# Will this change to a Trainium2 kernel pass its check?

The kernel runs 3 model parts in a row (ditxl, bertb, codegen350) on the 8 cores of one Trainium2 chip. It is written with Tile and Bass and kept as a source tree under src/, which a build step joins into one file. The check builds it, runs it in the instruction-level simulator with the race detector on, and compares the outputs with a reference. The source before the change passes.

## The change

~~~diff
--- a/src/bertb/config.py
+++ b/src/bertb/config.py
@@ -9,5 +9,5 @@
 B_V, B_O, G_A, B_A, B_DOWN, G_M, B_M, B_Q, B_K = 0, 6, 12, 18, 24, 30, 36, 42, 44
 C_GA, C_BA, C_UP, C_DOWN, ROWS = 46, 54, 62, 66, 74
 BROWS, WQKV, WO = 18, 20, 23
-WUP, WDN = (25, 26, 27, 28), (30, 31, 32, 33)
+WUP, WDN = (25, 26, 27, 28), (29, 30, 31, 32)
 
--- a/src/codegen350/config.py
+++ b/src/codegen350/config.py
@@ -5,5 +5,5 @@
 EPS = 1e-5
 PIECE = 24
 GROUP = 8
-KEYS = (34, 35, 24, 29)
+KEYS = (34, 35, 24, 33)
 
--- a/src/schedule.py
+++ b/src/schedule.py
@@ -75,14 +75,14 @@
     up.gelu(k, 1, 2, 3), up.gelu(k, 1, 3, 1), up.gelu(k, 1, 4, 2)
     ff.up(k), ff.residual(k)
     k.act.preload_act_table_set("natural_log_exp_and_others")
-    keys.turns(k, 3, (6, 7))
+    down.down(k, 1, 0, 2)
     ff.down(k)
-    keys.turned(k, k.pe, 5)
     ff.ln_start(k)
-    down.down(k, 1, 0, 2)
+    keys.turns(k, 3, (0, 3))
     ff.ln_end(k)
     cqkv.hand_over(k)
     k.pool.wait_ge(k.s.x_hand_c, exchange.RECV)
+    keys.turned(k, k.pe, 5)
     out.rows(k, 0)
     down.down(k, 1, 2, 7)
     rot.rotation(k, 5)
--- a/src/stream_order.py
+++ b/src/stream_order.py
@@ -18,11 +18,11 @@
     b.up(k, 2)
     wait(s.x_hand1, RECV)
     wait(s.op_pe, 10)
-    b.up(k, 3), g.keys(k, 3), b.down(k, 0)
+    b.up(k, 3), b.down(k, 0), b.down(k, 1)
     wait(s.x_bmix, RECV)
-    b.down(k, 1), b.down(k, 2)
+    b.down(k, 2)
     wait(s.rd_pe, 3)
-    b.down(k, 3), g.keys(k, 0)
+    b.down(k, 3), g.keys(k, 3), g.keys(k, 0)
     wait(s.bo_pe, 3)
     g.qkv(k)
     wait(s.up_pe, 10)
~~~

## Review

The diff changes the last of the four KEYS slots and the four WDN slots, and moves calls in src/schedule.py and src/stream_order.py. From src/stream_order.py: in what order do the weight streams load, and which waits stand ahead of each load?

~~~text
$ cat -n src/stream_order.py | sed -n '1,60p'
1	from src.bertb import load as b
2	from src.codegen350 import load as g
3	from src.common.exchange import RECV
4	from src.ditxl import load as d
5	def stream(k):
6	    s, wait = k.s, k.sp.wait_ge
7	    d.first(k)
8	    d.rows(k)
9	    d.second(k)
10	    b.rows(k)
11	    b.first(k)
12	    g.rows(k)
13	    g.keys(k, 2)
14	    wait(s.x_mix0, RECV)
15	    b.up(k, 0), b.up(k, 1)
16	    wait(s.at_pv, 2)
17	    wait(s.x_h2_02, RECV)
18	    b.up(k, 2)
19	    wait(s.x_hand1, RECV)
20	    wait(s.op_pe, 10)
21	    b.up(k, 3), g.keys(k, 3), b.down(k, 0)
22	    wait(s.x_bmix, RECV)
23	    b.down(k, 1), b.down(k, 2)
24	    wait(s.rd_pe, 3)
25	    b.down(k, 3), g.keys(k, 0)
26	    wait(s.bo_pe, 3)
27	    g.qkv(k)
28	    wait(s.up_pe, 10)
29	    g.keys(k, 1)
30	    wait(s.bu_pe, 3)
31	    g.ff(k, 0)
32	    wait(s.x_hand_c, RECV)
33	    wait(s.bd_pe, 2)
34	    for i in range(4):
35	        g.values(k, i)
36	    g.ff(k, 1), g.out(k)
37	    wait(s.late_v, 96)
~~~

The stream file shows that b.down 1 moves ahead of the x_bmix wait and keys 3 moves behind the rd_pe wait. From the names KEYS, WDN and WUP in the diff: where do these slots get used, and with which semaphores?

~~~text
$ grep -rnE 'KEYS|WDN|WUP|WQKV|\bWO\b|slot\(|rd_pe|op_pe|bu_pe|bd_pe|x_bmix' src
src/ditxl/down.py:11:            for i in (c.WDN, c.WDN + 1):
src/ditxl/down.py:48:    mm.then_inc(s.rd_pe, 1)
src/ditxl/down.py:49:    dve.wait_ge(s.rd_pe, 3 * u + p + 1)
src/ditxl/config.py:14:X, WM1, WK, WO, WM2, XO, WUP, WDN = (0, 1, 4, 5, 6, 7), 2, 8, 9, 11, 13, 15, 16
src/ditxl/up.py:9:        pe.wait_ge(k.ring[c.WUP % RING], 16 * (c.WUP // RING + 1))
src/ditxl/load.py:43:    issue(k, c.WO, [(t.d_wo[:, :5, :], wo[:, :5, :]), (t.d_wo[:, 5:, :], wo[:, 5:, :])])
src/ditxl/load.py:48:    issue(k, c.WUP, [(t.d_wup[:], kp(g("w_up"))), (t.d_wdn[:, :4, :], kp(wdn[0:512, :])), (t.d_wdn[:64, 4, :], wdn[512:576, :])])
src/ditxl/oproj.py:24:    last.then_inc(s.op_pe, 1)
src/ditxl/oproj.py:25:    dve.wait_ge(s.op_pe, PE * u + 1)
src/ditxl/oproj.py:29:        for i in (c.WO, c.WO + 1):
src/ditxl/oproj.py:37:        last.then_inc(s.op_pe, 1)
src/ditxl/oproj.py:38:        dve.wait_ge(s.op_pe, PE * u + 2 + g)
src/ditxl/oproj.py:46:    return Norm(t.d_r[:, u], t.d_rb[:, u], t.d_c[:, u], t.d_sq[:, u], t.d_rstd[:, u], t.d_t[:, u], t.eps6[:], c.D, STATS[u], (s.op_pe, s.op_dve, s.op_act), base)
src/common/attn.py:7:def slot(k, a, r):
src/common/attn.py:22:    ps = slot(k, a, r)
src/common/attn.py:30:    dve.reduce_max(a.nmax[:, h * n + i : h * n + i + 1], slot(k, a, r)[:, : 128 * n], axis=AX.X, negate=True).then_inc(s.at_max, 1)
src/common/attn.py:44:    ps = slot(k, a, r)
src/common/attn.py:55:    out, ps = a.qT[h][a.aug : a.aug + 1, first:last], slot(k, a, r)[a.aug : a.aug + 1, first:last]
src/common/attn.py:72:    ps = slot(k, a, r)
src/common/attn.py:80:    act.activation(a.pT[:, h, i, :], slot(k, a, r)[:, : 128 * n], ACT.Exp, scale=a.scale).then_inc(s.at_exp, 1)
src/common/sems.py:4:    "x_mix0 x_mix1 op_pe op_dve op_act x_h2_00 x_h2_01 x_h2_02 x_h2_10 x_h2_11 x_h2_12 up_pe up_act dn_pe dn_dve "
src/common/sems.py:5:    "x_ff_00 x_ff_01 x_ff_02 x_ff_10 x_ff_11 x_ff_12 rd_pe rd_dve "
src/common/sems.py:9:    "rows_b rows_u bc_pe bc_dve bf_dve x_hand0 x_hand1 bq_pe bq_act bq_dve x_bmix bo_pe bo_dve bo_act bu_pe bu_act bd_pe bd_dve bd_act br_pe br_act x_y1_0"
src/plan.py:34:C_WQKV, _ = c.wqkv(FIRST_AT)
src/plan.py:39:PLAN += C_WQKV + ROWS + B_ACTS + B_FIRST + C_ACTS + K0 + K1 + K2 + K3
src/stream_order.py:20:    wait(s.op_pe, 10)
src/stream_order.py:22:    wait(s.x_bmix, RECV)
src/stream_order.py:24:    wait(s.rd_pe, 3)
src/stream_order.py:30:    wait(s.bu_pe, 3)
src/stream_order.py:33:    wait(s.bd_pe, 2)
src/bertb/ff.py:21:                n = c.WUP[m // 6]
src/bertb/ff.py:28:        last.then_inc(s.bu_pe, 1)
src/bertb/ff.py:29:        act.wait_ge(s.bu_pe, q + 1)
src/bertb/ff.py:40:            n = c.WDN[n]
src/bertb/ff.py:48:                last.then_inc(s.bd_pe, 1)
src/bertb/ff.py:51:        dve.wait_ge(s.bd_pe, g + 1)
src/bertb/ff.py:57:    return Norm(t.b_r[:], t.b_rb[:], t.b_c[:], t.b_sq[:], t.b_rstd[:], t.b_t[:], t.eps5[:], c.D, STATS, (s.bd_pe, s.bd_dve, s.bd_act), {"pe": 2, "dve": 1, "act": 0})
src/bertb/config.py:11:BROWS, WQKV, WO = 18, 20, 23
src/bertb/config.py:12:WUP, WDN = (25, 26, 27, 28), (30, 31, 32, 33)
src/bertb/load.py:21:    issue(k, c.WO, [(t.b_wo[:], g("w_o").rearrange("(k p) n -> p k n", p=128))])
(49 lines in all)
~~~

Slot numbers are batch indexes: src/ditxl/up.py line 9 waits on ring[n % RING] for 16 * (n // RING + 1), and src/bertb/ff.py lines 21 and 40 read WUP and WDN. From k.ring and RING: what is RING, and how does issue number and post a batch?

~~~text
$ grep -rnE 'RING\b|\bring\b|def issue|issue\(|weights\(|KEYS|K[0-3]\b' src
src/ditxl/down.py:3:from src.common.stream import RING
src/ditxl/down.py:12:                pe.wait_ge(k.ring[i % RING], 16 * (i // RING + 1))
src/ditxl/stats.py:3:from src.common.stream import RING
src/ditxl/stats.py:8:    dve.wait_ge(k.ring[i % RING], 16 * (i // RING + 1))
src/ditxl/mod.py:4:from src.common.stream import RING
src/ditxl/mod.py:25:    pe.wait_ge(k.ring[load % RING], 16 * (load // RING + 1))
src/ditxl/mod.py:31:    pe.wait_ge(k.ring[load % RING], 16 * (load // RING + 1))
src/ditxl/own.py:2:from src.common.stream import RING
src/ditxl/own.py:8:        pe.wait_ge(k.ring[i % RING], 16 * (i // RING + 1))
src/ditxl/up.py:3:from src.common.stream import RING
src/ditxl/up.py:9:        pe.wait_ge(k.ring[c.WUP % RING], 16 * (c.WUP // RING + 1))
src/ditxl/load.py:1:from src.common.stream import RING, issue, issue_by_rank
src/ditxl/load.py:11:    k.act.wait_ge(k.ring[x % RING], 16 * (x // RING + 1))
src/ditxl/load.py:35:    issue(k, c.X[0], [tile(0), tile(1), (t.d_wm1[:], wm[0:128, :one]), (t.d_wm1b[:], wm[128:144, :one]), tile(2), tile(3), tile(4), tile(5)])
src/ditxl/load.py:37:    issue(k, c.WK, [(t.d_wqkv[:, 1], g("w_k").rearrange("(k p) n -> p k n", p=128))])
src/ditxl/load.py:43:    issue(k, c.WO, [(t.d_wo[:, :5, :], wo[:, :5, :]), (t.d_wo[:, 5:, :], wo[:, 5:, :])])
src/ditxl/load.py:46:    issue(k, c.WM2, [(t.d_wm2[:], wm[0:128, one:]), (t.d_wm2b[:], wm[128:144, one:])])
src/ditxl/load.py:48:    issue(k, c.WUP, [(t.d_wup[:], kp(g("w_up"))), (t.d_wdn[:, :4, :], kp(wdn[0:512, :])), (t.d_wdn[:64, 4, :], wdn[512:576, :])])
src/ditxl/qkv.py:2:from src.common.stream import RING
src/ditxl/qkv.py:19:    pe.wait_ge(k.ring[c.WK % RING], 16 * (c.WK // RING + 1))
src/ditxl/oproj.py:4:from src.common.stream import RING
src/ditxl/oproj.py:30:            pe.wait_ge(k.ring[i % RING], 16 * (i // RING + 1))
src/common/stream.py:1:RING = 8
src/common/stream.py:2:NAMES = [f"stream{i}" for i in range(RING)]
src/common/stream.py:3:def issue(k, first, loads):
src/common/stream.py:5:        if i >= RING:
src/common/stream.py:6:            k.sp.wait_ge(k.ring[i % RING], 16 * (i // RING))
src/common/stream.py:7:        k.sp.dma_start(dst, src).then_inc(k.ring[i % RING], 16)
src/common/stream.py:8:def issue_by_rank(k, first, count, loads_of):
src/common/stream.py:10:        if i >= RING:
src/common/stream.py:11:            k.sp.wait_ge(k.ring[i % RING], 16 * (i // RING))
src/common/stream.py:14:            k.sp.dma_start(dst, src).then_inc(k.ring[i % RING], 16)
src/common/kernel.py:15:        self.ring = [getattr(self.s, n) for n in STREAM]
src/plan.py:18:K0, k0_end = c.key(k0_at, 0, "oproj")
src/plan.py:22:C_WEIGHTS, weights_end = c.weights(b_ff_at)
src/plan.py:30:K1, k1_end = c.key(k1_at, 1, "bup")
src/plan.py:36:K2, k3_at = c.key(k2_at, 2, "load")
src/plan.py:37:K3, end = c.key(k3_at, 3, "load")
src/plan.py:39:PLAN += C_WQKV + ROWS + B_ACTS + B_FIRST + C_ACTS + K0 + K1 + K2 + K3
src/bertb/ff.py:3:from src.common.stream import RING
(56 lines in all)
~~~

src/plan.py line 39 puts K0 to K3 in the memory plan beside C_ACTS. From that line: at which offsets are K0 to K3 placed, and which other stages' tiles are placed on the same bytes?

~~~text
$ cat -n src/plan.py | sed -n '1,60p'
1	from concourse import mybir
2	from src.common.arena import BASE, END, run
3	from src.bertb import plan as b
4	from src.codegen350 import plan as c
5	from src.ditxl import plan as d
6	BF, F32 = mybir.dt.bfloat16, mybir.dt.float32
7	f, z = "load", "cout"
8	CONST, at = run(
9	    0,
10	    ("ident", [128, 128], BF, f, z), ("ones", [128, 128], BF, f, z), ("ident_f", [128, 128], F32, f, z), ("eps6", [128, 1], F32, f, z), ("eps5", [128, 1], F32, f, z),
11	)
12	D_COLS, at = d.columns(at)
13	B_COLS, at = b.columns(at)
14	C_CONSTS, EARLY_AT = c.consts(at)
15	EARLY, MIDDLE_AT = d.early(EARLY_AT)
16	D_FF, b_ff_at = d.ff(EARLY_AT)
17	B_FF, k0_at = b.ff(b_ff_at)
18	K0, k0_end = c.key(k0_at, 0, "oproj")
19	B_ROUND0, round0_end = b.over_round0(EARLY_AT)
20	C_RECEIVED, received_end = c.received(round0_end)
21	C_WO, _ = c.wo(EARLY_AT)
22	C_WEIGHTS, weights_end = c.weights(b_ff_at)
23	MIDDLE, ROWS_AT = d.middle(MIDDLE_AT)
24	ff_at = MIDDLE_AT + 20736
25	B_OVER_WO, over_wo_end = b.over_wo(MIDDLE_AT)
26	V012, _ = c.values(MIDDLE_AT, 0, 1, 2)
27	V3, _ = c.values(b_ff_at + 18432, 3)
28	C_VALUES = C_RECEIVED + V012 + V3 + C_WO
29	B_OVER_UP, k1_at = b.over_up(ff_at)
30	K1, k1_end = c.key(k1_at, 1, "bup")
31	ROWS, FIRST_AT = d.rows(ROWS_AT)
32	B_ACTS, acts_end = b.acts(ROWS_AT)
33	B_FIRST, k2_at = b.first(FIRST_AT)
34	C_WQKV, _ = c.wqkv(FIRST_AT)
35	C_ACTS, c_acts_end = c.acts(FIRST_AT + 13824)
36	K2, k3_at = c.key(k2_at, 2, "load")
37	K3, end = c.key(k3_at, 3, "load")
38	PLAN = CONST + D_COLS + B_COLS + C_CONSTS + EARLY + D_FF + B_FF + C_VALUES + C_WEIGHTS + MIDDLE + B_ROUND0 + B_OVER_WO + B_OVER_UP
39	PLAN += C_WQKV + ROWS + B_ACTS + B_FIRST + C_ACTS + K0 + K1 + K2 + K3
40	FREE = END - BASE - end
41	assert received_end <= EARLY_AT + 2 * 6912 and k0_end <= MIDDLE_AT and weights_end <= k0_at and over_wo_end <= ff_at and k1_end <= ff_at + 10368
42	assert c_acts_end <= k2_at and acts_end <= FIRST_AT, (c_acts_end - k2_at, acts_end - FIRST_AT)
43	assert FREE >= 0, FREE
44	LOADED = {"late_f": {"c_wdn"}, "late_v": {"c_v0", "c_v1", "c_v2", "c_v3", "c_wo"}}
45	LATE = LOADED["late_f"] | LOADED["late_v"]
46	NEW = {"c_nmax", "c_mrow", "c_ps", "c_dd", "c_u", "c_mix", "c_part"}
47	SUM = {"c_part", "c_pr", "c_blk", "c_y", "ident"}
48	NOT_FIRST = {"c_sb", "c_hid"}
49	FIRST = {n for n, *_ in PLAN} - LATE - NEW - NOT_FIRST - SUM | {"ident"}
50	SCORES = NOT_FIRST | {"c_k0", "c_k1", "c_k2", "c_k3", "c_qbd", "c_hT", "c_wup", "c_nm", "b_cols", "ident", "d_pr1", "d_mod", "d_r", "d_y", "d_out"}
51	SECOND = NEW | LATE | {"c_sb", "c_nm", "c_p", "c_xm", "c_z", "c_v", "c_hid", "c_hrow", "c_fr", "c_bdn", "ones", "ident"}
~~~

RING is 8 (src/common/stream.py line 1), each ring load from batch 8 on waits for the previous one of its residue, and k3 is a private region after k2 in src/plan.py lines 36 and 37. From B_FF, B_OVER_UP and B_OVER_WO in lines 17 to 30: where exactly do bertb's w_down tiles lie?

~~~text
$ cat -n src/bertb/plan.py | sed -n '1,70p'
1	from concourse import mybir
2	from src.common.arena import run
3	from src.bertb.config import D, E, FF, HC, KC, L, NT, ROWS, T
4	BF, F32 = mybir.dt.bfloat16, mybir.dt.float32
5	def columns(at):
6	    return run(at, ("b_rows", [ROWS, 128], BF, "load", "qkv"), ("b_cols", [128, ROWS], F32, "qkv", "cout"), ("b_up", [HC, 128], BF, "load", "bup"))
7	UP, DN = [128, KC, 768], [128, 6, D]
8	def first(at):
9	    return run(
10	        at,
11	        ("b_wqkv", [128, 3, KC, 128], BF, "load", "bqkv"), ("b_wo", [128, KC, D], BF, "load", "boproj"), ("b_pT", [128, 2, NT, T], BF, "battn", "battn"),
12	        ("b_wup0", UP, BF, "load", "bup"), ("b_wup1", UP, BF, "load", "bup"),
13	    )
14	def ff(at):
15	    return run(at, ("b_wup2", UP, BF, "oproj", "bup"), ("b_wup3", UP, BF, "oproj", "bup"), ("b_wdn0", DN, BF, "oproj", "bdn"))
16	def over_round0(at):
17	    return run(at, ("b_wdn3", DN, BF, "bqkv", "bdn"))
18	def over_wo(at):
19	    return run(at, ("b_wdn1", DN, BF, "upc", "bdn"), ("b_wdn2", DN, BF, "upc", "bdn"), ("b_out", [L, D], BF, "bout", "bout"))
20	def over_up(at):
21	    return run(at, ("b_hid", [128, HC, L], BF, "bup", "bdn"), ("b_x1b", [128, KC, L], F32, "bup", "bdn"))
22	def acts(at):
23	    ch = [128, KC, L]
24	    return run(
25	        at,
26	        ("b_xa", [128, 8, KC, L], BF, "upc", "bqkv"),
27	        *((f"b_{n}{h}", [128, T], BF, "upc", "battn") for n in ("qT", "kT") for h in range(2)),
28	        ("b_vT", [128, T], BF, "bqkv", "bqkv"), ("b_vA", [128, NT, 2, E + 1], BF, "upc", "battn"),
29	        ("b_nmax", [128, 2 * NT], BF, "battn", "battn"), ("b_rec", [128, NT, 1], F32, "battn", "battn"),
30	        ("b_mix", [128, NT, 128], BF, "battn", "battn"), ("b_mr", [L, 8, 128], BF, "upc", "boproj"), ("b_mT", ch, BF, "boproj", "boproj"),
31	        ("b_xb", ch, F32, "bqkv", "boproj"), ("b_r", ch, F32, "boproj", "bdn"), ("b_rb", ch, BF, "boproj", "bdn"), ("b_c", ch, BF, "boproj", "bdn"),
32	        ("b_sq", ch, BF, "boproj", "bdn"), ("b_rstd", [128, L], F32, "boproj", "bdn"), ("b_t", ch, BF, "boproj", "bdn"),
33	        ("b_x1", ch, BF, "boproj", "bdn"), ("b_y", ch, BF, "bdn", "bout"),
34	    )
~~~

From b.down in src/stream_order.py lines 21 to 25: which tiles and batch numbers does each b.up and b.down load write?

~~~text
$ cat -n src/bertb/load.py | sed -n '1,50p'
1	from src.common.stream import issue, issue_by_rank
2	from src.bertb import config as c
3	ROW_DMAS = 11
4	def rows(k):
5	    t, sp = k.t, k.sp
6	    sp.wait_ge(k.s.su_pool, 9)
7	    for at, name, n in (
8	        (c.B_V, "bertb_b_v", 6), (c.B_O, "bertb_b_o", 6), (c.G_A, "bertb_g_a", 6), (c.B_A, "bertb_b_a", 6), (c.B_DOWN, "bertb_b_down", 6),
9	        (c.G_M, "bertb_g_m", 6), (c.B_M, "bertb_b_m", 6), (c.C_GA, "codegen350_g_a", 8), (c.C_BA, "codegen350_b_a", 8),
10	        (c.C_UP, "codegen350_b_up", 4), (c.C_DOWN, "codegen350_b_down", 8),
11	    ):
12	        sp.dma_start(t.b_rows[at : at + n, :], k.ins[name].rearrange("(n p) -> n p", p=128)).then_inc(k.s.rows_b, 16)
13	    sp.dma_start(t.b_up[:], k.ins["bertb_b_up"].rearrange("(n p) -> n p", p=128)).then_inc(k.s.rows_u, 16)
14	def first(k):
15	    t, g = k.t, lambda n: k.ins["bertb_" + n]
16	    def mine(rank):
17	        at = slice(128 * c.pair(rank), 128 * c.pair(rank) + 128)
18	        small = [(t.b_rows[i : i + 2, :64], g("b_" + n)[at].rearrange("(h e) -> h e", e=64)) for i, n in ((c.B_Q, "q"), (c.B_K, "k"))]
19	        return small + [(t.b_wqkv[:, i], g("w_" + n)[:, at].rearrange("(k p) n -> p k n", p=128)) for i, n in enumerate("qkv")]
20	    issue_by_rank(k, c.BROWS, 5, mine)
21	    issue(k, c.WO, [(t.b_wo[:], g("w_o").rearrange("(k p) n -> p k n", p=128))])
22	def cut(k, i):
23	    g = lambda n: k.ins["bertb_" + n].rearrange("(k p) n -> p k n", p=128)
24	    t = k.t
25	    up, dn = (t.b_wup0, t.b_wup1, t.b_wup2, t.b_wup3)[i], (t.b_wdn0, t.b_wdn1, t.b_wdn2, t.b_wdn3)[i]
26	    return (up[:], g("w_up")[:, :, 768 * i : 768 * i + 768]), (dn[:], g("w_down")[:, 6 * i : 6 * i + 6, :])
27	def up(k, i):
28	    issue(k, c.WUP[i], [cut(k, i)[0]])
29	def down(k, i):
30	    issue(k, c.WDN[i], [cut(k, i)[1]])
~~~

From EARLY, D_FF, MIDDLE and ROWS in src/plan.py lines 15 to 31: which ditxl tiles lie at EARLY_AT, MIDDLE_AT and ROWS_AT, and until which stage?

~~~text
$ cat -n src/ditxl/plan.py | sed -n '1,75p'
1	from concourse import mybir
2	from src.common.arena import run
3	from src.ditxl.config import D, E, KC, L, M1, M2, NT, ROWS, T
4	BF, F32 = mybir.dt.bfloat16, mybir.dt.float32
5	def columns(at):
6	    col = [128, KC]
7	    return run(
8	        at,
9	        ("d_rows", [ROWS, 128], BF, "load", "ln1"), ("d_cols", [128, ROWS], F32, "ln1", "cattn"), ("d_bm", [128, M2], F32, "ln1", "attn"),
10	        ("d_rows1", [M1, 128], BF, "load", "ln1"), ("d_b1", [128, M1], F32, "ln1", "ln1"), ("d_cond", [2, 128], BF, "load", "ln1"), ("d_cc", [128, 2], F32, "ln1", "ln1"),
11	        ("d_th", [128, 2], F32, "ln1", "ln1"), ("d_half", [128, 2], F32, "ln1", "ln1"), ("d_silu", [128, 2], BF, "ln1", "attn"),
12	        ("d_m1", [128, M1], F32, "ln1", "ln1"), ("d_m1r", [M1, 128], F32, "ln1", "ln1"),
13	        ("d_sh1", col, F32, "ln1", "qkv"), ("d_sc1", col, F32, "ln1", "qkv"),
14	        ("d_m2", [128, M2], F32, "qkv", "attn"), ("d_m2r", [M2, 128], F32, "qkv", "attn"),
15	        ("d_mod", [128, 4, KC], F32, "attn", "cattn"), ("d_mbo", col, F32, "attn", "oproj"), ("d_mbd", col, F32, "attn", "cattn"),
16	        ("d_st", [128, NT, 3, 6], F32, "ln1", "ln1"), ("d_mv", [128, NT, 2], F32, "ln1", "ln1"), ("d_rs", [128, NT], F32, "ln1", "ln1"),
17	        ("d_nmax", [128, 2 * NT], BF, "attn", "attn"), ("d_rec", [128, NT, 1], F32, "attn", "attn"),
18	    )
19	def early(at):
20	    x, at = run(at, ("d_x", [128, NT, D], BF, "load", "ln1"), ("d_xh", [128, 3, D], BF, "ln1", "ln1"))
21	    p, _ = run(x[0][3], ("d_pT", [128, 2, NT, T], BF, "attn", "attn"))
22	    qk, _ = run(x[0][3], ("d_qk", [128, NT, 288], BF, "qkv", "qkv"))
23	    xt, at = run(at, ("d_xT", [128, KC, T], BF, "ln1", "ln1"), ("d_wm1", [128, 128 * M1], BF, "load", "ln1"), ("d_wm1b", [16, 128 * M1], BF, "load", "ln1"))
24	    w, _ = run(xt[0][3], ("d_wm2", [128, 128 * M2], BF, "qkv", "attn"), ("d_wm2b", [16, 128 * M2], BF, "qkv", "attn"))
25	    rest, at = run(
26	        at,
27	        ("d_hT", [128, KC, T], BF, "ln1", "qkv"), ("d_wqkv", [128, 3, KC, 144], BF, "load", "qkv"),
28	        *((f"d_{n}T{h}", [128, T], BF, "load", "attn") for n in "qk" for h in range(2)), ("d_vA", [128, NT, 2, E + 1], BF, "load", "attn"),
29	    )
30	    return x + p + qk + xt + w + rest, at
31	def middle(at):
32	    return run(at, ("d_wo", [128, KC, D], BF, "load", "oproj"), ("d_wup", [128, KC, 576], BF, "load", "boproj"), ("d_wdn", [128, 5, D], BF, "load", "cqkv"))
33	def rows(at):
34	    ch, f = [128, 2, KC, L], "oproj"
35	    first, mid = run(
36	        at,
37	        ("d_mix", [128, NT, 144], BF, "attn", "attn"), ("d_mr", [L, 2, 8, 144], BF, "load", f), ("d_xo", [2 * L, D], BF, "load", f),
38	        ("d_xb", ch, F32, "attn", f), ("d_mT", ch, BF, f, f), ("d_rb", ch, BF, f, f), ("d_c", ch, BF, f, f),
39	        ("d_sq", ch, BF, f, f), ("d_rstd", [128, 2, L], F32, f, f), ("d_t", ch, BF, f, f),
40	    )
41	    blocks, _ = run(mid, ("d_m1a", [M1, 8, 128], F32, "load", "ln1"), ("d_m2a", [M2, 8, 128], F32, "load", "attn"))
42	    last, end = run(
43	        mid,
44	        ("d_h2", ch, BF, f, "upn"), ("d_out", [L, 2, D], BF, "upn", "cattn"), ("d_r", ch, F32, f, "cattn"), ("d_y", ch, BF, "dnc", "cattn"),
45	    )
46	    return first + blocks + last, end
47	def ff(at):
48	    every = [128, 8, KC, L]
49	    return run(
50	        at,
51	        ("d_h2a0", every, BF, "oproj", "upn"), ("d_pr0", every, BF, "oproj", "upn"), ("d_h2a1", every, BF, "oproj", "boproj"),
52	        ("d_hid", [128, 5, 384], BF, "upc", "cqkv"), ("d_part", every, BF, "dnc", "cattn"), ("d_pr1", every, BF, "oproj", "cattn"),
53	    )
~~~

b_wdn1 lies at MIDDLE_AT over d_wo, which is live to oproj; b_wdn3 lies at EARLY_AT; batches 29 to 33 follow the new issue order. Open: d_wo readers against op_pe 10, k3 reads, engine order, PSUM. From the src/schedule.py hunk: which calls stand around the moved turns, turned and down.down?

~~~text
$ cat -n src/schedule.py | sed -n '34,112p'
34	    oproj.send_mix(k)
35	    mod.second_total(k, 4)
36	    own.own_rows(k, 4)
37	    bqkv.columns(k, 4)
38	    warm(k, 6, 4)
39	    oproj.project(k, 0), oproj.ln2_start(k, 0), oproj.ln2_end(k, 0), oproj.send_h2(k, 0)
40	    oproj.project(k, 1)
41	    up.up(k, 0)
42	    oproj.ln2_start(k, 1)
43	    up.up(k, 1)
44	    oproj.ln2_end(k, 1), oproj.send_h2(k, 1)
45	    k.act.preload_act_table(ACT.Gelu_apprx_tanh)
46	    up.up(k, 2)
47	    bqkv.fixed(k)
48	    down.residual(k, 0)
49	    down.down(k, 0, 0, 6)
50	    down.down(k, 0, 6, 9)
51	    down.total(k, 0, 0), bqkv.hand_over(k, 0)
52	    down.total(k, 0, 1), bqkv.hand_over(k, 1)
53	    for m in range(2):
54	        up.late(k, m, m + 1), up.gelu(k, 1, m, m + 1)
55	    k.act.preload_act_table_set("natural_log_exp_and_others")
56	def bertb(k):
57	    bqkv.products(k), bqkv.empty(k)
58	    bheads.run(k, lambda: (down.total(k, 0, 2), boproj.residual(k)))
59	    boproj.send_mix(k, 8)
60	    up.late(k, 2, 3)
61	    k.pe.wait_ge(k.s.up_act, 6)
62	    up.late(k, 3, 1)
63	    k.pe.wait_ge(k.s.at_mix, 8)
64	    keys.turns(k, 0, (0, 4, 5))
65	    keys.turned(k, k.pe, 3)
66	    boproj.project(k)
67	    k.pe.wait_ge(k.s.up_act, 7)
68	    up.late(k, 4, 2, 0, 4)
69	    boproj.ln_start(k)
70	    up.late(k, 4, 2, 4)
71	    boproj.ln_end(k)
72	    warm(k, 0, 6)
73	    rot.ranks(k), rot.masks(k)
74	    k.act.preload_act_table(ACT.Gelu_apprx_tanh)
75	    up.gelu(k, 1, 2, 3), up.gelu(k, 1, 3, 1), up.gelu(k, 1, 4, 2)
76	    ff.up(k), ff.residual(k)
77	    k.act.preload_act_table_set("natural_log_exp_and_others")
78	    keys.turns(k, 3, (6, 7))
79	    ff.down(k)
80	    keys.turned(k, k.pe, 5)
81	    ff.ln_start(k)
82	    down.down(k, 1, 0, 2)
83	    ff.ln_end(k)
84	    cqkv.hand_over(k)
85	    k.pool.wait_ge(k.s.x_hand_c, exchange.RECV)
86	    out.rows(k, 0)
87	    down.down(k, 1, 2, 7)
88	    rot.rotation(k, 5)
89	    k.pe.wait_ge(k.s.bd_act, 5)
90	    k.pe.wait_ge(k.s.ro_act, 1)
91	    keys.turns(k, 5, (6, 7, 0))
92	    bout.rows(k, 3)
93	    keys.turned(k, k.pe, 8)
94	    down.residual(k, 1)
95	def codegen350(k):
96	    cqkv.ln_start(k)
97	    down.down(k, 1, 7, 8)
98	    cqkv.ln_end(k)
99	    k.pe.wait_ge(k.s.cl_act, 2)
100	    keys.turns(k, 8, (6, 7, 1))
101	    k.pe.wait_ge(k.s.cr_dve, rot.ROT)
102	    k.pe.wait_ge(k.s.ro_act, 2)
103	    keys.turned(k, k.pe, 11)
104	    cqkv.products(k)
105	    k.pe.wait_ge(k.s.br_act, 1)
106	    down.down(k, 1, 8, 9)
107	    keys.turns(k, 11, (6,))
108	def codegen350_scores(k):
109	    k.act.preload_act_table(ACT.Gelu_apprx_tanh)
110	    k.pe.wait_ge(k.s.dn_dve, 18)
111	    cff.up(k, 0, 2)
112	    keys.turned(k, k.pe, 12)
~~~

keys.turns 3 gets (0, 3) for (6, 7) and moves behind ff.ln_start, with keys.turned 5 behind cqkv.hand_over; down.down(1, 0, 2) now precedes ff.down. From ff.up, ff.down and ff.ln_start in lines 76 to 83: which PSUM banks do they take, who reads those, and how does ff.down walk WDN?

~~~text
$ cat -n src/bertb/ff.py | sed -n '1,70p'
1	from src.common.kernel import ACT, ALU
2	from src.common.norm_t import Norm, affine, center, copies, mean_pe, scaled, variance
3	from src.common.stream import RING
4	from src.bertb import config as c
5	UP, DOWN, STATS = (0, 3, 1), (4, 5), (6, 7)
6	PER = c.HC // 3
7	def up(k):
8	    t, s, pe, act = k.t, k.s, k.pe, k.act
9	    pe.wait_ge(s.rows_u, 16)
10	    at = lambda q, i: k.bank(UP[q])[:, c.L * i : c.L * i + c.L]
11	    for q in range(3):
12	        if q:
13	            pe.wait_ge(s.up_act, 7 + q)
14	        for i in range(PER):
15	            m = PER * q + i
16	            pe.matmul(at(q, i), t.b_up[:], t.ident[: c.HC, m : m + 1].to_broadcast([c.HC, c.L]), start=i == 0, stop=False, skip_group_check=True)
17	    for q in range(3):
18	        for i in range(PER):
19	            m = PER * q + i
20	            if m % 6 == 0:
21	                n = c.WUP[m // 6]
22	                w = (t.b_wup0, t.b_wup1, t.b_wup2, t.b_wup3)[m // 6]
23	                pe.wait_ge(k.ring[n % RING], 16 * (n // RING + 1))
24	            for j in range(c.KC):
25	                if m == 0:
26	                    pe.wait_ge(s.bo_dve, 7 + j)
27	                last = pe.matmul(at(q, i), w[:, j, 128 * (m % 6) : 128 * (m % 6) + 128], t.b_x1[:, j, :], start=False, stop=j == c.KC - 1, skip_group_check=True)
28	        last.then_inc(s.bu_pe, 1)
29	        act.wait_ge(s.bu_pe, q + 1)
30	        act.activation(t.b_hid[:, PER * q : PER * q + PER, :], k.bank(UP[q])[:, : PER * c.L].rearrange("p (m l) -> p m l", l=c.L), ACT.Gelu_apprx_tanh).then_inc(s.bu_act, 1)
31	def residual(k):
32	    t, s, dve = k.t, k.s, k.dve
33	    dve.wait_ge(s.bo_dve, 12)
34	    dve.tensor_tensor(t.b_x1b[:], t.b_x1[:], t.b_cols[:, c.B_DOWN : c.B_DOWN + 6].unsqueeze(2).to_broadcast([128, c.KC, c.L]), ALU.add).then_inc(s.bd_dve, 1)
35	def down(k):
36	    t, s, pe, dve = k.t, k.s, k.pe, k.dve
37	    for q in range(3):
38	        pe.wait_ge(s.bu_act, q + 1)
39	        for n in ((0, 1), (2,), (3,))[q]:
40	            n = c.WDN[n]
41	            pe.wait_ge(k.ring[n % RING], 16 * (n // RING + 1))
42	        for f in range(c.KC):
43	            out = k.bank(DOWN[f // 3])[:, c.L * (f % 3) : c.L * (f % 3) + c.L]
44	            for j in range(PER * q, PER * q + PER):
45	                w = (t.b_wdn0, t.b_wdn1, t.b_wdn2, t.b_wdn3)[j // 6]
46	                last = pe.matmul(out, w[:, j % 6, 128 * f : 128 * f + 128], t.b_hid[:, j, :], start=j == 0 and f % 3 == 0, stop=j == c.HC - 1, skip_group_check=True)
47	            if q == 2 and f % 3 == 2:
48	                last.then_inc(s.bd_pe, 1)
49	    dve.wait_ge(s.bd_dve, 1)
50	    for g in range(2):
51	        dve.wait_ge(s.bd_pe, g + 1)
52	        f = slice(3 * g, 3 * g + 3)
53	        out = k.bank(DOWN[g])[:, : 3 * c.L].rearrange("p (f l) -> p f l", l=c.L)
54	        dve.tensor_tensor(t.b_r[:, f, :], out, t.b_x1b[:, f, :], ALU.add).then_inc(s.bd_dve, 1)
55	def ln(k):
56	    t, s = k.t, k.s
57	    return Norm(t.b_r[:], t.b_rb[:], t.b_c[:], t.b_sq[:], t.b_rstd[:], t.b_t[:], t.eps5[:], c.D, STATS, (s.bd_pe, s.bd_dve, s.bd_act), {"pe": 2, "dve": 1, "act": 0})
58	def ln_start(k):
59	    m = ln(k)
60	    copies(k, m, 2), mean_pe(k, m, 2), center(k, m, 2)
61	def ln_end(k):
62	    m, t = ln(k), k.t
63	    variance(k, m, 2), scaled(k, m, 2), affine(k, m, 2, t.b_y[:], t.b_cols[:, c.G_M : c.G_M + 6], t.b_cols[:, c.B_M : c.B_M + 6])
~~~

From down.down(k, 1, 0, 2) in src/schedule.py line 82: which PSUM banks does it write, which counts guard its banks, and who increments dn_pe and dn_dve in what order?

~~~text
$ cat -n src/ditxl/down.py | sed -n '1,60p'
1	from src.common import exchange
2	from src.common.kernel import ALU
3	from src.common.stream import RING
4	from src.ditxl import config as c
5	BANKS = ((0, 4, 5), (1, 2, 3))
6	SUM_BANKS = ((6, 7, 6), (1, 2, 1))
7	def down(k, u, first, last_chunk):
8	    t, s, pe, dve = k.t, k.s, k.pe, k.dve
9	    if first == 0:
10	        if u == 0:
11	            for i in (c.WDN, c.WDN + 1):
12	                pe.wait_ge(k.ring[i % RING], 16 * (i // RING + 1))
13	            pe.wait_ge(s.op_act, 12)
14	        else:
15	            dve.wait_ge(s.sent_ff, 3 * exchange.SENT)
16	    for m in range(first, last_chunk):
17	        if m >= 3:
18	            pe.wait_ge(s.dn_dve, 9 * u + m - 2)
19	        ps = k.bank(BANKS[u][m % 3])[:, :384]
20	        for j, n in enumerate(c.CHUNKS):
21	            if m == 0:
22	                pe.wait_ge(s.up_act, 5 * u + j + 1)
23	            mm = pe.matmul(ps, t.d_wdn[:n, j, 128 * m : 128 * m + 128], t.d_hid[:n, j, :], start=j == 0, stop=j == 4)
24	        mm.then_inc(s.dn_pe, 1)
25	        dve.wait_ge(s.dn_pe, 9 * u + m + 1)
26	        dve.tensor_copy(t.d_part[:, :, m, :], ps.rearrange("p (s l) -> p s l", s=8)).then_inc(s.dn_dve, 1)
27	        if m % 3 == 2:
28	            p = m // 3
29	            k.pool.wait_ge(s.dn_dve, 9 * u + m + 1)
30	            f = slice(m - 2, m + 1)
31	            exchange.scatter(k, (t.d_pr0, t.d_pr1)[u][:, :, f, :], t.d_part[:, :, f, :], getattr(s, f"x_ff_{u}{p}"), "R p S m l -> S p R m l", s.sent_ff)
32	def residual(k, u):
33	    t, dve = k.t, k.dve
34	    dve.tensor_tensor(t.d_r[:, u], t.d_r[:, u], t.d_mbd[:].unsqueeze(2).to_broadcast([128, c.KC, c.L]), ALU.add).then_inc(k.s.rd_dve, 1)
35	def total(k, u, p):
36	    t, s, pe, dve = k.t, k.s, k.pe, k.dve
37	    ps = k.bank(SUM_BANKS[u][p])[:, : 3 * c.L]
38	    f = slice(3 * p, 3 * p + 3)
39	    pe.wait_ge(getattr(s, f"x_ff_{u}{p}"), exchange.RECV)
40	    if u == 0:
41	        pe.wait_ge(s.up_act, 5)
42	    else:
43	        pe.wait_ge(s.dn_dve, 18)
44	    if p == 2:
45	        pe.wait_ge(s.rd_dve, 10 * u + 4)
46	    for r in range(8):
47	        mm = pe.matmul(ps, t.ident[:], (t.d_pr0, t.d_pr1)[u][:, r, f, :], start=r == 0, stop=r == 7)
48	    mm.then_inc(s.rd_pe, 1)
49	    dve.wait_ge(s.rd_pe, 3 * u + p + 1)
50	    if p == 0:
51	        dve.wait_ge(s.rd_dve, 10 * u + 1)
52	    for m in range(3):
53	        j = 3 * p + m
54	        dve.scalar_tensor_tensor(t.d_y[:, u, j, :], ps[:, c.L * m : c.L * m + c.L], t.d_mod[:, 3, j : j + 1], t.d_r[:, u, j, :], ALU.mult, ALU.add).then_inc(s.rd_dve, 1)
~~~

From keys.turns and keys.turned in src/schedule.py lines 78 and 80: how do the functions in src/codegen350/keys.py take their banks, batch number, and count, and on which engine does each wait run?

~~~text
$ grep -rnE '[a-z]' src/codegen350/keys.py
1:from src.common.kernel import BF
2:from src.common.stream import RING
3:from src.codegen350 import config as c
4:GROUPS = c.B // c.GROUP
5:def tile(k, b):
6:    t = k.t
7:    return (t.c_k0, t.c_k1, t.c_k2, t.c_k3)[b // c.PIECE], b % c.PIECE
8:def key_t(k, b):
9:    v, i = tile(k, b)
10:    return v[:, i, :]
12:def turn(k, r, bank):
13:    s, pe, engine = k.s, k.pe, (k.act, k.dve)[r % 2]
14:    first = c.GROUP * ORDER[r]
15:    v, i = tile(k, first)
16:    if i == 0:
17:        n = c.KEYS[first // c.PIECE]
18:        pe.wait_ge(k.ring[n % RING], 16 * (n // RING + 1))
19:    ps = k.bank(bank, dt=BF)
20:    for b in range(c.GROUP):
21:        last = pe.transpose(ps[:, 128 * b : 128 * b + 128], v[:, i + b, :], k.t.ident[:])
22:    last.then_inc(s.ck_pe, 1)
23:    engine.wait_ge(s.ck_pe, r + 1)
24:    out, src = v[:, i : i + c.GROUP, :], ps.rearrange("p (b n) -> p b n", n=128)
25:    if engine is k.act:
26:        engine.copy(out, src).then_inc(s.ck_act, 1)
27:    else:
28:        engine.tensor_copy(out, src).then_inc(s.ck_dve, 1)
29:def turns(k, first, banks):
30:    for i, bank in enumerate(banks):
31:        turn(k, first + i, bank)
32:def turned(k, engine, n):
33:    engine.wait_ge(k.s.ck_act, (n + 1) // 2)
34:    engine.wait_ge(k.s.ck_dve, n // 2)
~~~

ff.up takes banks 0, 3, 1, and ACT's Gelu reads bank 1 after bu_pe 3; down.down(1, 0, 2) writes banks 1 and 2, and in the old order ff.down, with its wait for bu_act up to 3, stood ahead of it. Moved turns use banks 0 and 3; keys.turned 5 precedes chunk 2 on bank 3. Open: the bank 1 Gelu. Who increments up_act, who waits for bu_act, and how are banks allocated?

~~~text
$ grep -rnE 'up_act|bu_act|bu_pe|op_pe|def bank|psum|def gelu|^PE\b|^PE,' src
src/main.py:25:    with nc.psum_tensor("banks", [128, 4096], mybir.dt.float32) as psum:
src/main.py:26:        k = Kernel(tc, ins, outs, NAMES, PLAN, psum)
src/ditxl/down.py:22:                pe.wait_ge(s.up_act, 5 * u + j + 1)
src/ditxl/down.py:41:        pe.wait_ge(s.up_act, 5)
src/ditxl/up.py:19:def gelu(k, u, m, bank):
src/ditxl/up.py:22:    act.activation(t.d_hid[:n, m, :], k.bank(bank)[:n, :384], ACT.Gelu_apprx_tanh, bias=t.d_cols[:n, c.B_UP + m : c.B_UP + m + 1]).then_inc(s.up_act, 1)
src/ditxl/oproj.py:6:PE, DVE, ACT = 6, 15, 6
src/ditxl/oproj.py:24:    last.then_inc(s.op_pe, 1)
src/ditxl/oproj.py:25:    dve.wait_ge(s.op_pe, PE * u + 1)
src/ditxl/oproj.py:37:        last.then_inc(s.op_pe, 1)
src/ditxl/oproj.py:38:        dve.wait_ge(s.op_pe, PE * u + 2 + g)
src/ditxl/oproj.py:46:    return Norm(t.d_r[:, u], t.d_rb[:, u], t.d_c[:, u], t.d_sq[:, u], t.d_rstd[:, u], t.d_t[:, u], t.eps6[:], c.D, STATS[u], (s.op_pe, s.op_dve, s.op_act), base)
src/schedule.py:61:    k.pe.wait_ge(k.s.up_act, 6)
src/schedule.py:67:    k.pe.wait_ge(k.s.up_act, 7)
src/schedule.py:139:    first = {(s.enda, 1): used(FIRST) + [k.psum[:]], (s.got0, 1): [k.y0[0][:, :], k.y1[:, :]]}
src/schedule.py:155:    with tc.tile_critical(name="scores", done={(s.end1, 1): used(SCORES) + [k.psum[:]], (s.got1, 1): [k.y0[1][:, :]]}):
src/schedule.py:162:    with tc.tile_critical(name="codegen350", done={(s.end, 1): used(SECOND) + [k.psum[:]]}):
src/schedule.py:165:    with tc.tile_critical(name="sum", done={(s.end2, 1): used(SUM) + [k.psum[:]]}):
src/common/sems.py:4:    "x_mix0 x_mix1 op_pe op_dve op_act x_h2_00 x_h2_01 x_h2_02 x_h2_10 x_h2_11 x_h2_12 up_pe up_act dn_pe dn_dve "
src/common/sems.py:9:    "rows_b rows_u bc_pe bc_dve bf_dve x_hand0 x_hand1 bq_pe bq_act bq_dve x_bmix bo_pe bo_dve bo_act bu_pe bu_act bd_pe bd_dve bd_act br_pe br_act x_y1_0"
src/common/kernel.py:8:    def __init__(self, tc, ins, outs, sems, plan, psum):
src/common/kernel.py:14:        self.psum = psum
src/common/kernel.py:16:    def bank(self, b, n=1, dt=F32):
src/common/kernel.py:17:        v = self.psum[:, b * BANK : (b + n) * BANK]
src/stream_order.py:20:    wait(s.op_pe, 10)
src/stream_order.py:30:    wait(s.bu_pe, 3)
src/bertb/ff.py:13:            pe.wait_ge(s.up_act, 7 + q)
src/bertb/ff.py:28:        last.then_inc(s.bu_pe, 1)
src/bertb/ff.py:29:        act.wait_ge(s.bu_pe, q + 1)
src/bertb/ff.py:30:        act.activation(t.b_hid[:, PER * q : PER * q + PER, :], k.bank(UP[q])[:, : PER * c.L].rearrange("p (m l) -> p m l", l=c.L), ACT.Gelu_apprx_tanh).then_inc(s.bu_act, 1)
src/bertb/ff.py:38:        pe.wait_ge(s.bu_act, q + 1)
src/codegen350/ff.py:15:def gelu(k):
~~~

All up_act increments come from up.gelu (src/ditxl/up.py line 22), and bu_act is awaited on PE in ff.down (src/bertb/ff.py line 38); up_act 10 precedes ff.up's Gelus. Banks are raw slices of one PSUM tensor. op_pe 10 is 6 + 2 + 2, the last projection increment of round 1 if g ends at 2, likely.

## Verdict

1. The change moves down.down(k, 1, 0, 2) ahead of ff.down, key turns 3 and 4 behind ff.ln_start onto banks 0 and 3, b.down 1 ahead of the x_bmix wait, and keys 3 to batch 33.
2. Batches: the order is WDN 29, 30, 31, 32, then keys 33 and 34, which matches the new numbers.
3. b_wdn1 lies over d_wo. The stream waits for op_pe 10 (src/stream_order.py line 20); with PE = 6, oproj.py line 38 gives 6 + 2 + g. This is the last projection count if g ends at 2; likely safe, the loop was not read.
4. Turns on banks 0 and 3: ff.down has waited for bu_act 3, so the Gelus are over. keys.turned 5 precedes chunk 2 on bank 3.
5. Heaviest: ff.up's third part fills bank 1 (UP = (0, 3, 1)), and ACT's Gelu reads it after bu_pe 3. down.down of round 1 writes its chunk 0 to bank 1 with start=True. Before, ff.down's PE wait for bu_act 3 (src/bertb/ff.py line 38) stood between. Now PE waits only for up_act 6 to 10 (down.py line 22), given by up.gelu, which ACT runs before ff.up's Gelus. The dve wait for sent_ff does not hold PE. Nothing orders the Gelu's read of bank 1 with PE's write. The race should fire.

Forecast: data race.

## The check

~~~text
tile_stack_ditxl_bertb_codegen350.py: 43 modules, 1842 lines
E   concourse.bass_interp.WorkerRaceCondition: Worker process crashed during simulation: 1 (exit code 1), 2 (exit code 1), 3 (exit code 1), 4 (exit code 1), 5 (exit code 1), 6 (exit code 1), 7 (exit code 1), 8 (exit code 1)
E   Worker 1 raised bass_rust.PsumBankConflict: PSUM bank conflict (core 0): Activation READ(banks) and the earlier PE WRITE(banks) both use PSUM bank 1, partitions 0-31, and nothing orders them: the earlier instruction is PE instruction #1165 and engine Activation is only synchronized with PE instructions through #1163. Two engines may not access one 2048-byte PSUM bank within the same 32-partition quadrant at the same time, reads included and whether or not their bytes overlap (here partitions 0-127 on PE and 0-127 on Activation): the bank is one single-ported RAM per partition and the hardware does not arbitrate. On trn2 the NEFF runs to completion and NRT reports TRAINIUM_NC_ERROR_TYPE_PSUM_COLLISION (NRT_EXEC_COMPLETED_WITH_ERR, code 1004), a colliding read can return corrupted data and a colliding Activation or DVE write is mostly dropped; measured for every pairing of a PE write, an Activation read or write and a DVE read or write in one block, clean across quadrants and across banks. Order the two with a semaphore wait, or put them on different banks. (neuron-cc's scheduler f
E   Prior Instruction I-3817 :  PE Matmult wait:S[up_act]>=7 out=[dt.float32@banks_set+512:[[4096, 128], [1, 384]]] in=[dt.bfloat16@timed_kernel/d_hid_156_set+384:[[1920, 128], [1, 384]], dt.bfloat16@timed_kernel/d_wdn_172_set+1152:[[5760, 128], [1, 128]]] start_tensor_calc=False stop_tensor_calc=False tile_size=(128, 128) tile_position=(0, 0)  layer=timed_kernel
E   Current Instruction I-3809 : ACT Activation wait:S[bu_pe]>=3 out=[dt.bfloat16@timed_kernel/b_hid_177_set+768:[[1152, 128], [1, 384]]] in=[dt.float32@banks_set+512:[[4096, 128], [1, 384]], 0, 1, 0] func=ActivationFunctionType.Gelu_apprx_tanh  update:S[bu_act]++1 layer=timed_kernel
E   Prior WRITE AP: PhysicalAccessPattern(ap=[[4096, 128], [1, 384]], offset=512, dtype=dt.float32, dynamic_ap_info=None, memref='banks', memsetref='banks_set', shape_register=None, bass_ap=None)
E   Current READ AP: PhysicalAccessPattern(ap=[[4096, 128], [1, 384]], offset=512, dtype=dt.float32, dynamic_ap_info=None, memref='banks', memsetref='banks_set', shape_register=None, bass_ap=None)
E   Prior Instruction Traceback:
E     File "test_sim_stack_ditxl_bertb_codegen350.py", line 1161, in test_tile_stack_ditxl_bertb_codegen350
E       _rtest()
E     File "test_sim_stack_ditxl_bertb_codegen350.py", line 867, in test_tile_stack_ditxl_bertb_codegen350
E       _ret = tile_stack_ditxl_bertb_codegen350_kernel(tc, ins, outs)
E     File "src/main.py:27, in tile_stack_ditxl_bertb_codegen350_kernel
E       schedule__program(k)
E     File "src/schedule.py:146, in schedule__program
E       schedule__bertb(k)
E     File "src/schedule.py:78, in schedule__bertb
E       ditxl_down__down(k, 1, 0, 2)
E     File "src/ditxl/down.py:23, in ditxl_down__down
E       mm = pe.matmul(ps, t.d_wdn[:n, j, 128 * m : 128 * m + 128], t.d_hid[:n, j, :], start=j == 0, stop=j == 4)
E   Current Instruction Traceback:
E     File "test_sim_stack_ditxl_bertb_codegen350.py", line 1161, in test_tile_stack_ditxl_bertb_codegen350
E       _rtest()
E     File "test_sim_stack_ditxl_bertb_codegen350.py", line 867, in test_tile_stack_ditxl_bertb_codegen350
E       _ret = tile_stack_ditxl_bertb_codegen350_kernel(tc, ins, outs)
E     File "src/main.py:27, in tile_stack_ditxl_bertb_codegen350_kernel
E       schedule__program(k)
E     File "src/schedule.py:146, in schedule__program
E       schedule__bertb(k)
E     File "src/schedule.py:76, in schedule__bertb
E       bertb_ff__up(k), bertb_ff__residual(k)
E     File "src/bertb/ff.py:30, in bertb_ff__up
E       act.activation(t.b_hid[:, bertb_ff__PER * q : bertb_ff__PER * q + bertb_ff__PER, :], k.bank(bertb_ff__UP[q])[:, : bertb_ff__PER * bertb_config__L].rearrange("p (m l) -> p m l", l=bertb_config__L), common_kernel__ACT.Gelu_apprx_tanh).then_inc(s.bu_act, 1)
E   (The other workers' errors are in this exception's `raised`, and on stderr.)
1 failed
~~~

## Finding the cause

The check says that PE's chunk matmul into bank 1 (src/ditxl/down.py line 23) and ACT's third Gelu of src/bertb/ff.py line 30 are unordered. A wait for bu_act 3 would order them; a different bank might avoid the stall. Which banks do the neighbouring calls use, and could one be free for UP[2]?

~~~text
$ grep -rnE 'bank\(|STATS|BANKS? *=|, UP\b|^warm|def warm' src
src/ditxl/down.py:5:BANKS = ((0, 4, 5), (1, 2, 3))
src/ditxl/down.py:6:SUM_BANKS = ((6, 7, 6), (1, 2, 1))
src/ditxl/down.py:19:        ps = k.bank(BANKS[u][m % 3])[:, :384]
src/ditxl/down.py:37:    ps = k.bank(SUM_BANKS[u][p])[:, : 3 * c.L]
src/ditxl/columns.py:7:    ps = k.bank(bank, dt=BF)[:, : c.M1]
src/ditxl/columns.py:15:    ps = k.bank(bank, dt=BF)[:, : c.ROWS]
src/ditxl/mod.py:10:    ps = k.bank(bank, dt=BF)[:, :2]
src/ditxl/mod.py:50:        last = pe.matmul(k.bank(bank)[:, :n], every[:, r, :], t.ident_f[:n, :n], start=r == 0, stop=r == 7)
src/ditxl/mod.py:53:    t, ps = k.t, k.bank(bank)
src/ditxl/mod.py:62:    ps = k.bank(bank)
src/ditxl/mod.py:80:    sums(k, k.bank(bank), k.t.d_wm2, range(c.M2), c.WM2)
src/ditxl/mod.py:82:    rest(k, k.bank(bank), k.t.d_wm2b, c.M2, c.WM2 + 1, k.t.d_m2, 4)
src/ditxl/mod.py:86:    rows(k, k.bank(bank), c.M2, t.d_m2, t.d_m2r, 4, 7)
src/ditxl/mod.py:94:    dve.tensor_add(t.d_mod[:].rearrange("p m f -> p (m f)"), k.bank(bank)[:, : c.M2], t.d_bm[:]).then_inc(s.md_dve, 1)
src/ditxl/own.py:9:    ps = k.bank(bank, dt=BF)[:, : c.KC * 2 * c.L].rearrange("p (f h l) -> p f h l", h=2, l=c.L)
src/ditxl/up.py:5:BANKS = (1, 2, 3, 6, 7)
src/ditxl/up.py:13:            last = pe.matmul(k.bank(BANKS[m])[:n, :384], t.d_wup[:, j, 128 * m : 128 * m + n], t.d_h2a0[:, :, j, :], start=j == 0, stop=j == c.KC - 1)
src/ditxl/up.py:22:    act.activation(t.d_hid[:n, m, :], k.bank(bank)[:n, :384], ACT.Gelu_apprx_tanh, bias=t.d_cols[:n, c.B_UP + m : c.B_UP + m + 1]).then_inc(s.up_act, 1)
src/ditxl/up.py:30:        last = pe.matmul(k.bank(bank)[:n, :384], t.d_wup[:, j, 128 * m : 128 * m + n], t.d_h2a1[:, :, j, :], start=j == 0, stop=j == c.KC - 1)
src/ditxl/qkv.py:4:TILE_BANK = (6, 7, 0, 1, 2, 3)
src/ditxl/qkv.py:5:V_BANK = (4, 5)
src/ditxl/qkv.py:6:TURN_BANK = ((6, 0), (2, 6))
src/ditxl/qkv.py:23:            last = pe.matmul(k.bank(TILE_BANK[n])[:, :288], t.d_hT[:, j, 128 * n : 128 * n + 128], t.d_wqkv[:, 0:2, j, :], start=j == 0, stop=j == c.KC - 1)
src/ditxl/qkv.py:29:        src = k.bank(TILE_BANK[n])[:, :288]
src/ditxl/qkv.py:35:    ps = k.bank(V_BANK[u])
src/ditxl/qkv.py:50:        ps = k.bank(TURN_BANK[h][i], 2)
src/ditxl/qkv.py:59:    ps, bias = k.bank(TURN_BANK[h][i], 2)[: c.E, : c.T], t.d_cols[: c.E, at : at + 1]
src/ditxl/out.py:4:BANKS = ((0, 4), (1, 2))
src/ditxl/out.py:9:        ps = k.bank(b, dt=BF)[: c.L, :]
src/ditxl/ln1.py:16:    slot, xh = k.bank(3 * (j % 2), 3), t.d_xh[:, j % 3, :]
src/ditxl/ln1.py:22:    slot = k.bank(3 * (j % 2), 3)[:, : 128 * c.KC].rearrange("p (f n) -> p f n", n=128)
src/ditxl/oproj.py:9:STATS = ((6, 7), (5, 0))
src/ditxl/oproj.py:18:    ps = k.bank(TURN[u], dt=BF)[:, : c.KC * c.L].rearrange("p (f l) -> p f l", l=c.L)
src/ditxl/oproj.py:32:        out = k.bank(GROUP[u][g])
src/ditxl/oproj.py:46:    return Norm(t.d_r[:, u], t.d_rb[:, u], t.d_c[:, u], t.d_sq[:, u], t.d_rstd[:, u], t.d_t[:, u], t.eps6[:], c.D, STATS[u], (s.op_pe, s.op_dve, s.op_act), base)
src/common/warm.py:1:def warm(k, bank, n):
src/common/warm.py:4:        k.pe.matmul(k.bank(bank), k.t.ident[:], rhs, start=True, stop=True)
src/common/norm_t.py:15:    ps = k.bank(m.banks[0])[:, : m.tokens]
src/common/norm_t.py:23:    ps = k.bank(m.banks[0])[:, : m.tokens].unsqueeze(1).to_broadcast(shape)
src/common/norm_t.py:30:    ps = k.bank(m.banks[1])[:, : m.tokens]
(90 lines in all)
~~~

From boproj.ln_end and rot.ranks in src/schedule.py lines 71 to 73: which PSUM banks do boproj's projection and norm write, and which engine reads them?

~~~text
$ grep -rnE '[a-z]' src/bertb/boproj.py
grep: src/bertb/boproj.py: No such file or directory
~~~

From Norm, mean_pe and variance imported by src/bertb/ff.py line 2: in which banks do the statistics go, and which engine reads each of them under which count?

~~~text
$ cat -n src/common/norm_t.py | sed -n '1,70p'
1	from src.common.kernel import ACT, ALU
2	class Norm:
3	    def __init__(self, r, rb, c, sq, rstd, t, eps, width, banks, sems, base, sums=None):
4	        self.r, self.rb, self.c, self.sq, self.rstd, self.t, self.eps, self.width = r, rb, c, sq, rstd, t, eps, width
5	        self.banks, self.pe, self.dve, self.act, self.base = banks, *sems, base
6	        self.chunks, self.tokens = r.shape[1], r.shape[2]
7	        self.sums = list(range(self.chunks)) if sums is None else sums
8	def copies(k, m, groups):
9	    n = m.chunks // groups
10	    for g in range(groups):
11	        k.act.wait_ge(m.dve, m.base["dve"] + g + 1)
12	        k.act.copy(m.rb[:, n * g : n * g + n, :], m.r[:, n * g : n * g + n, :]).then_inc(m.act, 1)
13	def mean_pe(k, m, groups):
14	    n = m.chunks // groups
15	    ps = k.bank(m.banks[0])[:, : m.tokens]
16	    for i, j in enumerate(m.sums):
17	        if i < m.chunks and i % n == 0:
18	            k.pe.wait_ge(m.act, m.base["act"] + i // n + 1)
19	        last = k.pe.matmul(ps, k.t.ones[:], m.rb[:, j, :], start=i == 0, stop=i == len(m.sums) - 1)
20	    last.then_inc(m.pe, 1)
21	def center(k, m, groups):
22	    shape = [128, m.chunks, m.tokens]
23	    ps = k.bank(m.banks[0])[:, : m.tokens].unsqueeze(1).to_broadcast(shape)
24	    k.dve.wait_ge(m.pe, m.base["pe"] + 1)
25	    k.dve.wait_ge(m.dve, m.base["dve"] + groups)
26	    k.dve.scalar_tensor_tensor(m.c, ps, 1.0 / m.width, m.r, ALU.mult, ALU.subtract, reverse1=True).then_inc(m.dve, 1)
27	    k.act.wait_ge(m.dve, m.base["dve"] + groups + 1)
28	    k.act.activation(m.sq, m.c, ACT.Square, scale=float(m.width) ** -0.5).then_inc(m.act, 1)
29	def variance(k, m, groups):
30	    ps = k.bank(m.banks[1])[:, : m.tokens]
31	    k.pe.wait_ge(m.act, m.base["act"] + groups + 1)
32	    for i, j in enumerate(m.sums):
33	        last = k.pe.matmul(ps, k.t.ones[:], m.sq[:, j, :], start=i == 0, stop=i == len(m.sums) - 1)
34	    last.then_inc(m.pe, 1)
35	    k.act.wait_ge(m.pe, m.base["pe"] + 2)
36	    k.act.activation(m.rstd, ps, ACT.Ln, bias=m.eps).then_inc(m.act, 1)
37	    k.act.wait_ge(m.act, m.base["act"] + groups + 2)
38	    k.act.activation(m.rstd, m.rstd, ACT.Exp, scale=-0.5).then_inc(m.act, 1)
39	def scaled(k, m, groups):
40	    k.dve.wait_ge(m.act, m.base["act"] + groups + 3)
41	    k.dve.tensor_mul(m.t, m.c, m.rstd.unsqueeze(1).to_broadcast([128, m.chunks, m.tokens])).then_inc(m.dve, 1)
42	def affine(k, m, groups, out, gain, bias, of=None):
43	    k.dve.wait_ge(m.dve, m.base["dve"] + groups + 2)
44	    for j in range(out.shape[1]):
45	        i = j if of is None else of[j]
46	        k.dve.tensor_scalar(out[:, j, :], m.t[:, i, :], gain[:, j : j + 1], bias[:, j : j + 1], ALU.mult, ALU.add).then_inc(m.dve, 1)
~~~

src/bertb/boproj.py does not exist; norm_t.py showed that DVE reads the first statistics bank (line 26) and ACT the second (line 36). From the name boproj in src/schedule.py: which banks do the bertb output projection and its norm use?

~~~text
$ grep -rnE 'bank|STATS|GROUP|OUT|wait_ge|then_inc|^def ' src/bertb/oproj.py
6:TURN, GROUP, STATS = 0, (4, 5), (6, 7)
7:def residual(k):
9:    dve.wait_ge(s.rd_dve, 7)
10:    dve.wait_ge(s.bc_dve, 1)
11:    dve.tensor_tensor(t.b_xb[:], t.d_y[:, 0, : c.KC, :], t.b_cols[:, c.B_O : c.B_O + 6].unsqueeze(2).to_broadcast([128, c.KC, c.L]), ALU.add).then_inc(s.bo_dve, 1)
12:def send_mix(k, at_mix):
13:    k.pool.wait_ge(k.s.at_mix, at_mix)
15:def project(k):
17:    ps = k.bank(TURN, dt=BF)[:, : c.KC * c.L].rearrange("p (f l) -> p f l", l=c.L)
18:    pe.wait_ge(s.x_bmix, exchange.RECV)
21:    last.then_inc(s.bo_pe, 1)
22:    dve.wait_ge(s.bo_pe, 1)
23:    dve.tensor_tensor(t.b_mT[:], ps, t.b_cols[:, c.B_V : c.B_V + 6].unsqueeze(2).to_broadcast([128, c.KC, c.L]), ALU.add).then_inc(s.bo_dve, 1)
24:    pe.wait_ge(k.ring[c.WO % RING], 16 * (c.WO // RING + 1))
25:    pe.wait_ge(s.bo_dve, 2)
27:        out = k.bank(GROUP[g])[:, : 3 * c.L]
32:        last.then_inc(s.bo_pe, 1)
33:        dve.wait_ge(s.bo_pe, 2 + g)
35:        dve.tensor_tensor(t.b_r[:, f, :], out.rearrange("p (f l) -> p f l", l=c.L), t.b_xb[:, f, :], ALU.add).then_inc(s.bo_dve, 1)
36:def ln(k):
38:    return Norm(t.b_r[:], t.b_rb[:], t.b_c[:], t.b_sq[:], t.b_rstd[:], t.b_t[:], t.eps5[:], c.D, STATS, (s.bo_pe, s.bo_dve, s.bo_act), {"pe": 3, "dve": 2, "act": 0})
39:def ln_start(k):
42:def ln_end(k):
~~~

From rot.ranks, rot.masks in src/schedule.py line 73 and keys.turns after it: which banks do codegen350's functions write or read?

~~~text
$ grep -rnE 'k\.bank\(|STATS|BANKS? *=' src/codegen350
src/codegen350/ff.py:7:    ps = k.bank(HID)[:, : 4 * c.B].rearrange("p (m b) -> p m b", m=4)
src/codegen350/ff.py:17:    ps = k.bank(HID)[:, : 4 * c.B].rearrange("p (m b) -> p m b", m=4)
src/codegen350/ff.py:25:        o, at = k.bank(SHARE[a])[: c.B, :], slice(512 * a, 512 * a + 512)
src/codegen350/ff.py:30:    o, at = k.bank(SHARE[a])[: c.B, :], slice(512 * a, 512 * a + 512)
src/codegen350/ff.py:38:        o, at = k.bank(SHARE[a])[: c.B, :], slice(512 * a, 512 * a + 512)
src/codegen350/ff.py:43:    act.copy(t.c_part[:, :512], k.bank(SHARE[0])[: c.B, :]).then_inc(s.cf_act, 1)
src/codegen350/ff.py:45:    dve.tensor_copy(t.c_part[:, 512:], k.bank(SHARE[1])[: c.B, :]).then_inc(s.cf_dve, 1)
src/codegen350/ff.py:51:    ps = k.bank(SUM)[: c.B, :128]
src/codegen350/scores.py:6:    return k.bank(bank)[:, : 4 * c.B].rearrange("p (i b) -> p i b", i=4)
src/codegen350/scores.py:20:    tp = k.bank(TURN, dt=BF)[: c.B, :256].rearrange("b (r n) -> b r n", r=2)
src/codegen350/scores.py:21:    own = k.bank(SELF)[: c.B, :2]
src/codegen350/scores.py:34:    row = k.bank(ROW)[0:1, : 2 * c.B].rearrange("p (h b) -> p h b", h=2)
src/codegen350/scores.py:43:    ps, sp = four(k, S), k.bank(SP)[:, : 2 * c.B]
src/codegen350/scores.py:57:    den = k.bank(DEN)[:, : 2 * c.B].rearrange("p (h b) -> p h b", h=2)
src/codegen350/rot.py:26:    ps = k.bank(bank)[:, 0:2]
src/codegen350/qkv.py:5:BANKS = {"q": 0, "k": 4, "v": 5, "qr": 1, "kr": 2}
src/codegen350/qkv.py:6:STATS = (6, 7)
src/codegen350/qkv.py:13:    return Norm(t.c_x[:], t.c_x[:], t.c_c[:], t.c_sq[:], t.c_rstd[:], t.c_t[:], t.eps5[:], c.D, STATS, (s.cl_pe, s.cl_dve, s.cl_act), base, c.SUMS)
src/codegen350/qkv.py:29:        ps = k.bank(BANKS[n])[:, : c.B]
src/codegen350/qkv.py:39:        act.copy(t.c_v[:, h, :], k.bank(BANKS["v"])[64 * h : 64 * h + 64, : c.B]).then_inc(s.cq_act, 1)
src/codegen350/qkv.py:40:    qr = k.bank(BANKS["qr"])[:, : 4 * c.B].rearrange("p (i b) -> p i b", i=4)
src/codegen350/qkv.py:41:    kr = k.bank(BANKS["kr"])[:, : 2 * c.B].rearrange("p (h b) -> p h b", h=2)
src/codegen350/qkv.py:43:    dve.tensor_copy(t.c_q[:], k.bank(BANKS["q"])[:, : c.B]).then_inc(s.cq_dve, 1)
src/codegen350/qkv.py:49:    dve.tensor_copy(t.c_k[:], k.bank(BANKS["k"])[:, : c.B]).then_inc(s.cq_dve, 1)
src/codegen350/keys.py:19:    ps = k.bank(bank, dt=BF)
~~~

src/bertb/oproj.py line 6 shows projection banks 0, 4, 5 and statistics 6, 7; norm_t.py line 36 has ACT read bank 7. That read stands before up.gelu(k, 1, 2, 3) in ACT's order. If ff.up's third part uses bank 7 and leaves bank 1 to down.down, does the kernel pass with the overlap kept?

The message names PSUM bank 1: PE's matmul of down.down(k, 1, 0, 2) (src/ditxl/down.py line 23, chunk 0, BANKS[1][0] = 1) is unordered with ACT's third Gelu of ff.up (src/bertb/ff.py line 30, UP[2] = 1). The line moved up in src/schedule.py now runs on PE before ff.down, whose wait for bu_act 3 used to order them; up_act 6 to 10 come from earlier Gelus. Bank 7 is free for UP[2]: its last reader there is ACT's Ln of the oproj norm, ahead of up.gelu 3, and ff.up's PE waits for up_act 9 before its third part. The next printed writer of bank 7, variance in ff.ln_end, follows ff.down's bu_act 3 wait. For bank 1, up_act 9 covers the Gelu of ditxl chunk 3.

~~~diff
--- a/src/bertb/ff.py
+++ b/src/bertb/ff.py
@@ -2,7 +2,7 @@
 from src.common.norm_t import Norm, affine, center, copies, mean_pe, scaled, variance
 from src.common.stream import RING
 from src.bertb import config as c
-UP, DOWN, STATS = (0, 3, 1), (4, 5), (6, 7)
+UP, DOWN, STATS = (0, 3, 7), (4, 5), (6, 7)
 PER = c.HC // 3
 def up(k):
     t, s, pe, act = k.t, k.s, k.pe, k.act
~~~

The bank 1 conflict should go, and down.down can still start before ff.up's last Gelu ends. Batch numbers and the moved key turns are consistent on the lines read, so the check likely passes; an unread user of bank 7 between oproj and ff.up is the main remaining doubt.

~~~text
tile_stack_ditxl_bertb_codegen350.py: 43 modules, 1842 lines
Relative error of output 0 in the simulator: 2.491e-03
Relative error of output 1 in the simulator: 5.698e-03
Relative error of output 2 in the simulator: 7.306e-03
1 passed
~~~

## Why

The change puts down.down(k, 1, 0, 2) ahead of ff.down in src/schedule.py. Chunk 0 then writes PSUM bank 1 (src/ditxl/down.py, BANKS[1][0]) with nothing ordering it against the read of bank 1, UP[2], by ACT's third Gelu in src/bertb/ff.py. In the old order, PE's wait for bu_act 3 in ff.down stood between the two. Chunk 0's matmuls wait for up_act 6 to 10, which up.gelu raises earlier in ACT's order. The changed kernel stopped with WorkerRaceCondition, PsumBankConflict on bank 1, naming these two instructions. With UP[2] changed to bank 7 and nothing else, the check passed, which bears this out.

In these runs, chunk 0's write to bank 1 held when it came after PE's wait for bu_act 3 or when the third Gelu read bank 7, and failed with neither.

Read before the verdict: src/stream_order.py:1-60, src/plan.py:1-60, src/bertb/plan.py:1-70, src/bertb/load.py:1-50, src/ditxl/plan.py:1-75, src/schedule.py:34-112, src/bertb/ff.py:1-70, src/ditxl/down.py:1-60.
